# Will this change to a Trainium2 kernel pass its check?

The kernel runs 3 model parts in a row (ast, sdxl, stablelm) on the 8 cores of one Trainium2 chip. It is written with Tile and Bass and kept as a source tree under src/, which a build step joins into one file. The check builds it, runs it in the instruction-level simulator with the race detector on, and compares the outputs with a reference. The source before the change passes.

## The change

~~~diff
--- a/src/ast/attention.py
+++ b/src/ast/attention.py
@@ -2,11 +2,9 @@
 from src.common import norm, selfattention
 from src.common.env import BF16, F32, P, TOK
 from src.common.headsplit import HALF
-def run(env, i, x, stats, cols, late, rows, bias, loads, waiting):
+def run(env, i, x, stats, cols, late, rows, bias, waiting):
     mem, w = env.mem, {n: env.ins["ast_w_" + n][i] for n in ("q", "k", "v", "o", "up", "down")}
     own, weights = selfattention.load(env, SPLIT, KT, w["q"], w["k"], w["v"]), {}
-    if loads:
-        loads()
     hT = mem.tile("hT", [P, 2, KT, HALF], BF16)
     norm.to_features(env, x, D, stats, EPS, lambda: cols["g_a"], lambda: cols["b_a"], hT[:].rearrange("p a k t -> p k a t"), busy=9 if i else 4)
     bias.ready()
@@ -14,7 +12,7 @@
         weights["o"] = env.stream.load(w["o"], O_CUTS, run=1)
         weights["up"] = env.stream.load(w["up"], UP_CUTS[: EARLY[i]])
     x, stats = selfattention.run(
-        env, SPLIT, hT, x, KT, own, weights, mem.tile("x_mid", [TOK, D], F32), rows["o"], busy=(12, 10)[i], bias=bias, bias_v=lambda: late["b_v"], loads=(load,), waiting=waiting)
+        env, SPLIT, hT, x, KT, own, weights, mem.tile("x_mid", [TOK, D], F32), rows["o"], busy=(12, 20)[i], bias=bias, bias_v=lambda: late["b_v"], loads=(load,), waiting=waiting)
     weights["up"].pieces += env.stream.load(w["up"], UP_CUTS[EARLY[i] :]).pieces
     weights["down"] = env.stream.load(w["down"], DOWN_CUTS, run=1)
     return x, stats, weights
--- a/src/ast/layer.py
+++ b/src/ast/layer.py
@@ -40,9 +40,9 @@
         self.early, self.late = Layered(vectors.early, i), Layered(vectors.late, i)
         self.rows = {n[2:]: row[i] for n, row in vectors.rows.items()}
         self.bias = Biases(vectors, i)
-    def attention(self, x, stats, loads=None, waiting=None):
+    def attention(self, x, stats, waiting=None):
         self.env.mem.scope = self.scope
-        return attention.run(self.env, self.i, x, stats, self.early, self.late, self.rows, self.bias, loads, waiting)
+        return attention.run(self.env, self.i, x, stats, self.early, self.late, self.rows, self.bias, waiting)
     def ffn(self, x, stats, weights, out, again=None):
         self.env.mem.scope = self.scope
         return ffn.run(self.env, self.i, x, stats, weights, self.late, self.rows, out, again)
--- a/src/common/norm.py
+++ b/src/common/norm.py
@@ -20,19 +20,21 @@
         nc.scalar.activation(rstd[:], mv[:, 1:2], ACT.Ln, bias=env.epsilon(eps, self.t))
         nc.scalar.activation(rstd[:], rstd[:], ACT.Exp, scale=-0.5)
         return mv[:, 0:1], rstd[:]
-def turned(env, x, d, stats, eps, finish, busy=8):
+def turned(env, x, d, stats, eps, finish, busy=8, work=None):
     nc, mem = env.nc, env.mem
-    keep_warm(env, busy)
     mean, rstd = stats.finish(eps)
     kt, t = d // P, x.shape[0]
     z = mem.tile("z", [t, d], BF16)
     nc.vector.tensor_scalar(z[:], x[:, :d], mean, rstd, op0=ALU.subtract, op1=ALU.mult)
+    if work:
+        work()
+    keep_warm(env, busy)
     banks = [mem.bank([P, -(-kt // 2), t], BF16) for _ in range(2)]
     for k in range(kt):
         nc.tensor.transpose(banks[k % 2][:, k // 2, :], z[:, k::kt], env.ident[:t, :t])
     for k in range(kt):
         finish(k, banks[k % 2][:, k // 2, :])
-def to_features(env, x, d, stats, eps, gain, bias, out, busy=8):
+def to_features(env, x, d, stats, eps, gain, bias, out, busy=8, work=None):
     def finish(k, ps):
         g, b = gain()[:, k : k + 1], bias()[:, k : k + 1]
         if len(out.shape) == 4:
@@ -41,5 +43,5 @@
             env.nc.scalar.activation(out[:, k], ps, ACT.Identity, scale=g, bias=b)
         else:
             env.nc.vector.tensor_scalar(out[:, k], ps, g, b, op0=ALU.mult, op1=ALU.add)
-    turned(env, x, d, stats, eps, finish, busy)
+    turned(env, x, d, stats, eps, finish, busy, work)
 
--- a/src/schedule.py
+++ b/src/schedule.py
@@ -29,7 +29,7 @@
     x, stats, weights = asts[0].attention(x, stats, waiting=lambda: consts.build_late(env))
     mem.scope = "ast0"
     x, stats = asts[0].ffn(x, stats, weights, mem.tile("x_end", [TOK, AST_D], F32))
-    x, stats, weights = asts[1].attention(x, stats, loads=lambda: sdxl.scoped(sdxl.source.load), waiting=lambda: sdxl.scoped(sdxl.source.make))
+    x, stats, weights = asts[1].attention(x, stats)
     lm.scoped(lm.tables.prepare)
     mem.scope = "ast"
     y0 = mem.tile("y0", [TOK, SDXL_D], BF16)
--- a/src/sdxl/cross_attention.py
+++ b/src/sdxl/cross_attention.py
@@ -5,8 +5,9 @@
     mem = env.mem
     w_o = env.stream.load(env.ins["sdxl_w_co"], SQUARE_CUTS)
     hT = mem.tile("hT", [P, KT, TOK], BF16)
-    norm.to_features(env, x, D, stats, EPS, lambda: cols["g_c"], lambda: cols["b_c"], hT, busy=11)
+    norm.to_features(env, x, D, stats, EPS, lambda: cols["g_c"], lambda: cols["b_c"], hT, busy=0, work=source.make)
     qkv.queries(env, w_q, hT, KT, 0)
+    source.turn_keys()
     mix = mem.tile("mix", [TOK, D], BF16)
     crossattend.cross_attend(env, HEADS, source.key, source.value, mix, lambda: qkv.queries(env, w_q, hT, KT, 1))
     mixT = mem.tile("mixT", [P, KT, TOK], BF16)
--- a/src/sdxl/layer.py
+++ b/src/sdxl/layer.py
@@ -10,18 +10,11 @@
         self.env = env
         self.cols = Columns(env, small, pick("g_a", "b_a", "g_c", "b_c", "g_m", "b_m"), pick("b_gate", "b_up"))
         self.rows = {n: row[0] for n, row in rows(env, small, "rows", pick("b_o", "b_co", "b_down")).items()}
-    def scoped(self, work):
-        before, self.env.mem.scope = self.env.mem.scope, "sdxl"
-        work()
-        self.env.mem.scope = before
     def run(self, x, stats, out, at_queries, next_layer):
         env, cols, rows, self.env.mem.scope = self.env, self.cols, self.rows, "sdxl"
         env.nc.vector.tensor_copy(x[:, AST_D:], x[:, : D - AST_D])
         own = selfattention.load(env, SPLIT, KT, *(env.ins["sdxl_w_" + n] for n in "qkv"))
-        def waiting():
-            self.source.turn_keys()
-            at_queries()
-        x, stats, w_cq = self_attention.run(env, x, stats, own, cols, rows["b_o"], waiting)
+        x, stats, w_cq = self_attention.run(env, x, stats, own, self.source, cols, rows["b_o"], at_queries)
         x, stats = cross_attention.run(env, x, stats, w_cq, self.source, cols, rows["b_co"])
         return ffn.run(env, x, stats, cols, rows["b_down"], out, *next_layer)
 
--- a/src/sdxl/memory.py
+++ b/src/sdxl/memory.py
@@ -19,7 +19,7 @@
             ps = self.env.mem.bank([P, 8, P], BF16, ring="spare")
             for k in range(8):
                 self.env.nc.tensor.transpose(ps[:, k, :], self.src[:, k0 + k :: MEM_KT], self.env.ident[:])
-            self.env.copy(self.memT[:, k0 : k0 + 8, :], ps[:], "act" if k0 else "dve")
+            self.env.copy(self.memT[:, k0 : k0 + 8, :], ps[:], "act")
     def product(self, name, region):
         ps, own = self.env.mem.bank([P, MINE], F32, ring="spare"), self.env.mem.tile("own_c" + name, [P, MINE], BF16)
         for k in range(MEM_KT):
--- a/src/sdxl/plan.py
+++ b/src/sdxl/plan.py
@@ -5,8 +5,8 @@
     table = (
         ("cols", 4 * 70, 1, "setup", "sdxl.gate_up"), ("direct", 2 * 60, 1, "setup", "sdxl.norm"), ("packed", 2 * P, 1, "setup", "sdxl.norm"),
         ("rows", 2 * D, 1, "setup", "sdxl.down"),
-        ("mem_in", 2 * MEM_D, 1, "ast0.up", "ast1.norm"), ("memT", 2 * MEM_D, 1, "ast1.norm", "ast1.norm"),
-        ("own_ck", D // 4, 1, "ast1.norm", "ast1.attend"), ("own_cv", D // 4, 1, "ast1.norm", "ast1.attend"), ("mem_kT", 2 * D, 1, "sdxl.qkv", "sdxl.cross"),
+        ("mem_in", 2 * MEM_D, 1, "sdxl.qkv", "sdxl.cq"), ("memT", 2 * MEM_D, 1, "sdxl.cq", "sdxl.cq"),
+        ("own_ck", D // 4, 1, "sdxl.cq", "sdxl.cross"), ("own_cv", D // 4, 1, "sdxl.cq", "sdxl.cross"), ("mem_kT", 2 * D, 1, "sdxl.cq", "sdxl.cross"),
         ("x_self", 4 * D, 1, "sdxl.out", "sdxl.co"), ("x_cross", 4 * D, 1, "sdxl.co", "sdxl.down"),
         ("z", 2 * D, 1, "sdxl.norm", "sdxl.gate_up"), ("hT", 2 * KT * TOK, 1, "sdxl.norm", "sdxl.gate_up"),
         ("flat", KT * CORES * TOK, 2, "sdxl.qkv", "sdxl.qkv"), ("kept", 2 * CORES * TOK, 1, "sdxl.qkv", "sdxl.qkv"),
--- a/src/sdxl/self_attention.py
+++ b/src/sdxl/self_attention.py
@@ -2,12 +2,13 @@
 from src.common.env import BF16, F32, P, TOK
 from src.common.headsplit import HALF
 from src.sdxl.config import D, EPS, KT, O_CUTS, SPLIT, SQUARE_CUTS
-def run(env, x, stats, own, cols, row, waiting):
+def run(env, x, stats, own, source, cols, row, waiting):
     mem, weights = env.mem, {}
     hT = mem.tile("hT", [P, 2, KT, HALF], BF16)
     norm.to_features(env, x, D, stats, EPS, lambda: cols["g_a"], lambda: cols["b_a"], hT[:].rearrange("p a k t -> p k a t"))
     def load():
         weights["o"] = env.stream.load(env.ins["sdxl_w_o"], O_CUTS, run=1)
+        source.load()
         weights["cq"] = env.stream.load(env.ins["sdxl_w_cq"], SQUARE_CUTS)
     x, stats = selfattention.run(
         env, SPLIT, hT, x, KT, own, weights, mem.tile("x_self", [TOK, D], F32), row, busy=24, loads=(load,), waiting=waiting)
~~~

## Review

The change moves the loading and making of the memory keys and values from the second AST layer to the SDXL layer. What do load, make, turn_keys, key and value in src/sdxl/memory.py do, and which tiles and queues do they touch?

~~~text
$ cat -n src/sdxl/memory.py | sed -n '1,70p'
1	from src.common.env import BF16, CORES, F32, HEAD, P
2	from src.sdxl.config import D, MEM_D, MEM_KT
3	MINE = D // CORES
4	PAIRS = D // P
5	class Memory:
6	    def __init__(self, env):
7	        self.env = env
8	    def load(self):
9	        env = self.env
10	        self.w = {n: env.stream.load(env.ins["sdxl_w_c" + n], [(0, MEM_KT, 0, MINE)]) for n in "kv"}
11	        self.src = env.mem.tile("mem_in", [P, MEM_D], BF16)
12	        env.nc.sync.dma_start(out=self.src[:], in_=env.ins["sdxl_mem"][:, :])
13	    def make(self):
14	        self.turn()
15	        self.keys, self.values = (self.product(n, region) for n, region in (("k", "r3a"), ("v", "r3b")))
16	    def turn(self):
17	        self.memT = self.env.mem.tile("memT", [P, MEM_KT, P], BF16)
18	        for k0 in range(0, MEM_KT, 8):
19	            ps = self.env.mem.bank([P, 8, P], BF16, ring="spare")
20	            for k in range(8):
21	                self.env.nc.tensor.transpose(ps[:, k, :], self.src[:, k0 + k :: MEM_KT], self.env.ident[:])
22	            self.env.copy(self.memT[:, k0 : k0 + 8, :], ps[:], "act" if k0 else "dve")
23	    def product(self, name, region):
24	        ps, own = self.env.mem.bank([P, MINE], F32, ring="spare"), self.env.mem.tile("own_c" + name, [P, MINE], BF16)
25	        for k in range(MEM_KT):
26	            self.env.nc.tensor.matmul(ps[:], lhsT=self.memT[:, k, :], rhs=self.w[name].at(k, 0, MINE), start=k == 0, stop=k == MEM_KT - 1)
27	        self.env.nc.scalar.copy(own[:], ps[:])
28	        out = self.env.net.region(region, D)
29	        self.env.net.gather(out.rearrange("p (r f) -> p r f", r=CORES), own[:], "R p f -> S p R f")
30	        return out
31	    def turn_keys(self):
32	        self.kT = self.env.mem.tile("mem_kT", [P, PAIRS, P], BF16)
33	        for g, m0 in enumerate(range(0, PAIRS, PAIRS // 2)):
34	            ps = self.env.mem.bank([P, PAIRS // 2, P], BF16, ring="spare")
35	            for m in range(PAIRS // 2):
36	                self.env.nc.tensor.transpose(ps[:, m, :], self.keys[:, (m0 + m) * P : (m0 + m + 1) * P], self.env.ident[:])
37	            self.env.copy(self.kT[:, m0 : m0 + PAIRS // 2], ps[:], ("dve", "act")[g])
38	    def key(self, pair):
39	        return self.kT[:, pair, :]
40	    def value(self, h):
41	        return self.values[:, h * HEAD : (h + 1) * HEAD]
~~~

The change edits the lifetimes of mem_in, memT, own_ck, own_cv and mem_kT. Which tiles does src/sdxl/plan.py list, and in which phases does each live?

~~~text
$ cat -n src/sdxl/plan.py | sed -n '1,60p'
1	from src.common.env import CORES, P, TOK
2	from src.sdxl.config import D, KT, MEM_D, MINE, SPLIT
3	STAGES = ["sdxl." + s for s in ("norm", "qkv", "attend", "out", "cq", "cross", "co", "gate_up", "down")]
4	def buffers():
5	    table = (
6	        ("cols", 4 * 70, 1, "setup", "sdxl.gate_up"), ("direct", 2 * 60, 1, "setup", "sdxl.norm"), ("packed", 2 * P, 1, "setup", "sdxl.norm"),
7	        ("rows", 2 * D, 1, "setup", "sdxl.down"),
8	        ("mem_in", 2 * MEM_D, 1, "ast0.up", "ast1.norm"), ("memT", 2 * MEM_D, 1, "ast1.norm", "ast1.norm"),
9	        ("own_ck", D // 4, 1, "ast1.norm", "ast1.attend"), ("own_cv", D // 4, 1, "ast1.norm", "ast1.attend"), ("mem_kT", 2 * D, 1, "sdxl.qkv", "sdxl.cross"),
10	        ("x_self", 4 * D, 1, "sdxl.out", "sdxl.co"), ("x_cross", 4 * D, 1, "sdxl.co", "sdxl.down"),
11	        ("z", 2 * D, 1, "sdxl.norm", "sdxl.gate_up"), ("hT", 2 * KT * TOK, 1, "sdxl.norm", "sdxl.gate_up"),
12	        ("flat", KT * CORES * TOK, 2, "sdxl.qkv", "sdxl.qkv"), ("kept", 2 * CORES * TOK, 1, "sdxl.qkv", "sdxl.qkv"),
13	        ("kT", 2 * CORES * TOK, 2, "sdxl.qkv", "sdxl.attend"), ("values", 12 * SPLIT.width, 1, "sdxl.qkv", "sdxl.attend"), ("p", 2 * CORES * TOK, 4, "sdxl.attend", "sdxl.attend"),
14	        ("full", 12 * SPLIT.own, 1, "sdxl.attend", "sdxl.out"), ("shared", 6 * 64, 1, "sdxl.attend", "sdxl.out"),
15	        ("p4", 2 * 4 * P, 3, "sdxl.cross", "sdxl.cross"), ("pT4", 2 * 4 * TOK, 3, "sdxl.cross", "sdxl.cross"),
16	        ("mix", 2 * D, 1, "sdxl.attend", "sdxl.co"), ("mixT", 2 * KT * TOK, 1, "sdxl.attend", "sdxl.co"),
17	        ("hid", 2 * MINE // P * CORES * TOK, 1, "sdxl.gate_up", "sdxl.down"),
18	        ("gelu", 4 * 4 * TOK, 3, "sdxl.gate_up", "sdxl.gate_up"),
19	        ("part", 2 * 6 * 512, 2, "sdxl.down", "sdxl.down"), 
20	    )
21	    return {("sdxl", name): rest for name, *rest in table}
~~~

Those lines show that make gathers the keys into region r3a and the values into r3b, and that the plan lists 27 kinds of tile and nine sdxl stages. Where are all regions, sends, gathers and scatters in src/, so that the complete list of users of r3a and r3b is seen?

~~~text
$ grep -rnE 'region|\.gather\(|\.scatter\(|\.send\(|\.arrived|"r[0-9]|exchanges|behind' src
src/sdxl/config.py:23:DOWN_PLACES = ("r0a", "r0b", "r1a")
src/sdxl/memory.py:15:        self.keys, self.values = (self.product(n, region) for n, region in (("k", "r3a"), ("v", "r3b")))
src/sdxl/memory.py:23:    def product(self, name, region):
src/sdxl/memory.py:28:        out = self.env.net.region(region, D)
src/sdxl/memory.py:29:        self.env.net.gather(out.rearrange("p (r f) -> p r f", r=CORES), own[:], "R p f -> S p R f")
src/sdxl/ffn.py:6:PLACES = ("r2a", "r2b")
src/common/spreadffn.py:12:        half = env.net.region(places[a], CORES * kt * HALF).rearrange("p (r f) -> p r f", r=CORES)
src/common/spreadffn.py:13:        arrival = env.net.gather(half, hT[:, a].rearrange("p k t -> p (k t)"), "R p f -> S p R f", arrival)
src/common/spreadffn.py:60:        got[b] = env.net.region(places[b], CORES * (n1 - n0), rows=TOK).rearrange("p (r d) -> p r d", r=CORES)
src/common/spreadffn.py:61:        env.net.scatter(got[b], part[:], "R (S j) i d -> S (i j) R d", j=16)
src/common/selfattention.py:31:        arrival = back.send(name, tile)
src/common/plan.py:13:REGIONS = {"r0a": 8192, "r0b": 8192, "r1a": 4096, "r2a": 7680, "r2b": 7680} | {"r1b": 4096, "r3a": 4096, "r3b": 2560, "r4": 1024}
src/common/headsplit.py:6:HALVES = ("r0a", "r0b")
src/common/headsplit.py:7:FULL, SHARED = "r1b", "r4"
src/common/headsplit.py:40:            "full": env.net.region(FULL, CORES * split.own, rows=TOK).rearrange("t (r d) -> t r d", r=CORES),
src/common/headsplit.py:41:            "shared": env.net.region(SHARED, CORES * HEAD, rows=HALF).rearrange("t (r d) -> t r d", r=CORES),
src/common/headsplit.py:44:        return self.env.net.scatter(self.landed[name], mixed[:], "R (S j) i d -> S (i j) R d", j=16)
src/common/exchange.py:5:    def __init__(self, env, stack, regions, results, exchanges):
src/common/exchange.py:7:        self.tiles = {name: env.mem.tile(name, [P, size // 2], BF16) for name, size in regions.items()}
src/common/exchange.py:10:        self.cc = stack.enter_context(env.tc.collective(replica_groups=GROUPS, shared_outs=outs, sems=exchanges))
src/common/exchange.py:12:    def region(self, name, n, at=0, rows=P):
src/common/exchange.py:14:    def send(self, out, own, behind=None, **pattern):
src/common/exchange.py:17:        if behind is not None:
src/common/exchange.py:18:            after(self.env, self.cc.last_trigger, behind)
src/common/exchange.py:22:    def gather(self, out, own, pattern, behind=None, **sizes):
src/common/exchange.py:23:        return self.arrived(*self.send(out, own, behind, repeat=pattern, sizes=sizes or None))
src/common/exchange.py:24:    def scatter(self, out, own, pattern, behind=None, **sizes):
src/common/exchange.py:25:        return self.arrived(*self.send(out, own, behind, rearrange=pattern, sizes=sizes or None))
src/common/exchange.py:26:    def result(self, name, y, out, behind=None, parts=1):
src/common/exchange.py:30:            self.gather(every[:, part], y[:, part], "R p f -> S (R p) f", behind)
src/stablelm/enter.py:13:            half = env.net.region(("r2a", "r2b")[g], CORES * HALF * OWN).rearrange("p (r f) -> p r f", r=CORES)
src/stablelm/enter.py:14:            arrivals.append(env.net.gather(half, zT[:, g * HALF : (g + 1) * HALF, :].rearrange("p k t -> p (k t)"), "R p f -> S p R f", arrivals[0] if g else None))
src/stablelm/enter.py:18:    slices = env.net.region("r1b", D, rows=TOK).rearrange("p (r c) -> p r c", r=CORES)
src/stablelm/enter.py:19:    env.net.scatter(slices, x[:], "R p (S c) -> S p R c", arrivals[1])
src/stablelm/attention.py:128:        part = env.net.region(("r0a", "r0b", "r1a")[i], CORES * PAIRS * (n1 - n0)).rearrange("p (r f) -> p r f", r=CORES)
src/stablelm/attention.py:129:        env.net.gather(part, units.own[i][:].rearrange("p m t -> p (m t)"), "R p f -> S p R f")
src/stablelm/qkv.py:28:            self.did("product", u, last, self.s.pe, self.acc[u], self.w, *(self.env.net.tiles[r] for r in ("r2a", "r2b")))
src/stablelm/out.py:18:        every = env.net.region(("r2a", "r2b", "r3a")[i], D, rows=n).rearrange("p (r c) -> p r c", r=CORES)
src/stablelm/out.py:19:        env.net.gather(every, own[:n], "R p c -> S p R c")
~~~

The grep shows the memory tensors in r3a and r3b, with stablelm/out.py lines 18 and 19 as the other place that gathers into r3a; src/common/plan.py line 13 gives its size. In what order do the layers run in src/schedule.py?

~~~text
$ cat -n src/schedule.py | sed -n '1,47p'
1	from src.ast import layer as ast_layer
2	from src.ast.config import D as AST_D
3	from src.common import acttables, consts, plan
4	from src.common.arena import Arena
5	from src.common.env import BF16, F32, SBUF_BYTES, TOK, Env
6	from src.common.exchange import Net
7	from src.common.small import Small
8	from src.common.stream import Stream
9	from src.sdxl import layer as sdxl_layer
10	from src.sdxl.config import D as SDXL_D
11	from src.stablelm import layer as stablelm_layer
12	from src.stablelm.config import D as LM_D
13	def run(stack, tc, ins, outs):
14	    env = Env(tc, ins, outs)
15	    mem = env.mem = Arena(stack, tc, plan.buffers(), plan.stages(), plan.LATE)
16	    env.stream = Stream(env, mem.early_end, SBUF_BYTES)
17	    env.net = Net(env, stack, plan.REGIONS, plan.RESULTS, plan.EXCHANGES)
18	    env.pid = env.nc.sync.partition_id()
19	    stack.enter_context(tc.manual_schedule())
20	    acttables.use(env, acttables.EXP)
21	    first, rest, others = Small(env, "small0"), Small(env, "small1"), Small(env, "small2")
22	    consts.build(env)
23	    x, stats = ast_layer.enter(env)
24	    vectors = ast_layer.Vectors(env, first, rest)
25	    sdxl, lm = sdxl_layer.Layer(env, others), stablelm_layer.Layer(env, others)
26	    asts = [ast_layer.Layer(env, i, vectors) for i in range(2)]
27	    env.stream.between = {1: rest} | {4 + i: group for i, group in enumerate(others.split(2))}
28	    lm.folded.clear()
29	    x, stats, weights = asts[0].attention(x, stats, waiting=lambda: consts.build_late(env))
30	    mem.scope = "ast0"
31	    x, stats = asts[0].ffn(x, stats, weights, mem.tile("x_end", [TOK, AST_D], F32))
32	    x, stats, weights = asts[1].attention(x, stats, loads=lambda: sdxl.scoped(sdxl.source.load), waiting=lambda: sdxl.scoped(sdxl.source.make))
33	    lm.scoped(lm.tables.prepare)
34	    mem.scope = "ast"
35	    y0 = mem.tile("y0", [TOK, SDXL_D], BF16)
36	    for cols in (sdxl.cols, lm.cols):
37	        cols.get(next(iter(cols.at)))
38	    _, stats = asts[1].ffn(x, stats, weights, y0, again=(slice(0, 384), slice(384, 512)))
39	    mem.scope = "lm"
40	    y1 = mem.tile("x2", [TOK, LM_D], BF16)
41	    def at_gates(arrival):
42	        lm.scoped(lm.load_rest)
43	        env.net.result("y0", y0[:, :AST_D], outs[0], arrival)()
44	    stats = sdxl.run(
45	        y0, stats, y1, at_queries=lambda: lm.scoped(lm.tables.build),
46	        next_layer=(lambda: lm.scoped(lm.load_first), at_gates, lambda: lm.scoped(lm.fold_first), lm.aside))
47	    lm.run(y1, stats, lambda arrival: env.net.result("y1", y1[:, :SDXL_D], outs[1], arrival, parts=2))
~~~

What do the constants of src/common/plan.py say on regions, exchanges and stages?

~~~text
$ cat -n src/common/plan.py | sed -n '1,24p'
1	from src.ast import plan as ast_plan
2	from src.common.env import P
3	from src.sdxl import plan as sdxl_plan
4	from src.stablelm import plan as stablelm_plan
5	SHARED = {
6	    "ident": (2 * P, 1), "eps": (64, 2), "ones": (2 * 3 * 96, 1), "one": (2, 1), "fuel": (2 * 512, 1), "stats": (6 * 4 * 5, 2), "mv": (8, 4), "rstd": (4, 4),
7	    "top": (32, 6), "sums": (32, 4), "inv": (32, 4),
8	}
9	UNTIL = {
10	    "queries": (2 * 10 * 2 * 96, 1, "sdxl.cross"), "pT": (2 * 6 * P, 3, "sdxl.attend"),
11	    "both": (12, 1, "sdxl.attend"), "mine": (8, 1, "sdxl.attend"), "units": (2 * 15 * P, 1, "sdxl.attend"),
12	}
13	REGIONS = {"r0a": 8192, "r0b": 8192, "r1a": 4096, "r2a": 7680, "r2b": 7680} | {"r1b": 4096, "r3a": 4096, "r3b": 2560, "r4": 1024}
14	LATE = "sdxl.gate_up"
15	RESULTS = {"y0": (768, 768), "y1": (768, 1280)}
16	EXCHANGES = 36
17	def stages():
18	    return ["setup", *ast_plan.STAGES, *sdxl_plan.STAGES, *stablelm_plan.STAGES]
19	def buffers():
20	    order = stages()
21	    out = {("", name): (size, copies, order[0], order[-1]) for name, (size, copies) in SHARED.items()}
22	    out |= {("", name): (size, copies, order[0], last) for name, (size, copies, last) in UNTIL.items()}
23	    out |= {("", name): (size, 1, order[0], order[-1]) for name, size in REGIONS.items()}
24	    return out | ast_plan.buffers() | sdxl_plan.buffers() | stablelm_plan.buffers()
~~~

How does src/common/arena.py hand out a tile or a bank of ring spare?

~~~text
$ cat -n src/common/arena.py | sed -n '1,56p'
1	ALIGN = 64
2	BANK = 2048
3	RINGS = {
4	    "one": (0, 1, 2, 3, 4, 5, 6, 7),
5	    "scores": (0, 2), "turned": (4, 5), "mixed": (6, 7),
6	    "second": (4, 5),
7	    "spare": (0, 1, 2, 3),
8	    "cross": (0, 1, 2), "cross_turned": (4, 5), "cross_mixed": (6, 7),
9	    "lm_product": (0, 1, 2, 3, 4, 5), "lm_turn": (6, 7),
10	    "lm_scores": (0, 1), "lm_turned": (2, 3), "lm_mixed": (4, 5), "lm_out": (6, 7),
11	}
12	def place(buffers, stages, late):
13	    at = {name: i for i, name in enumerate(stages)}
14	    placed, offsets, ends = [], {}, []
15	    is_late = lambda key: at[buffers[key][2]] >= at[late]
16	    for key in sorted(buffers, key=lambda key: (is_late(key), -buffers[key][0])):
17	        if is_late(key) and not ends:
18	            ends.append(max(o + n for o, n, _, _ in placed))
19	        size, copies, first, last = buffers[key]
20	        size = -(-size // ALIGN) * ALIGN
21	        born, dies = at[first], at[last]
22	        assert born <= dies, key
23	        offsets[key] = []
24	        for _ in range(copies):
25	            taken = sorted((o, o + n) for o, n, b, d in placed if b <= dies and born <= d)
26	            spot = 0
27	            for lo, hi in taken:
28	                if spot + size <= lo:
29	                    break
30	                spot = max(spot, hi)
31	            placed.append((spot, size, born, dies))
32	            offsets[key].append(spot)
33	    return offsets, ends[0], max(o + n for o, n, _, _ in placed)
34	class Arena:
35	    def __init__(self, stack, tc, buffers, stages, late):
36	        self.offsets, self.early_end, self.late_end = place(buffers, stages, late)
37	        self.limits = {key: entry[0] for key, entry in buffers.items()}
38	        self.turn, self.ring_turn = dict.fromkeys(self.offsets, 0), dict.fromkeys(RINGS, 0)
39	        self.scope = ""
40	        self.pool = stack.enter_context(tc.sbuf_pool(name="arena", bufs=1))
41	        self.psum = stack.enter_context(tc.psum_pool(name="banks", bufs=1))
42	    def tile(self, name, shape, dtype):
43	        key = (self.scope, name) if (self.scope, name) in self.offsets else ("", name)
44	        size = 4 if "32" in str(dtype) else 2
45	        for n in shape[1:]:
46	            size *= n
47	        assert size <= self.limits[key], (key, size, self.limits[key])
48	        spots = self.offsets[key]
49	        self.turn[key] += 1
50	        return self.pool.tile(shape, dtype, name=name, offset=spots[(self.turn[key] - 1) % len(spots)])
51	    def bank_at(self, shape, dtype, place):
52	        return self.psum.tile(shape, dtype, name="bank%d" % place, offset=BANK * place)
53	    def bank(self, shape, dtype, ring="one"):
54	        places = RINGS[ring]
55	        self.ring_turn[ring] += 1
56	        return self.psum.tile(shape, dtype, name=ring, offset=BANK * places[(self.ring_turn[ring] - 1) % len(places)])
~~~

In src/common/stream.py, how does a load claim space?

~~~text
$ cat -n src/common/stream.py | sed -n '1,80p'
1	from src.common.env import BF16, P
2	from src.common.order import after
3	ALIGN = 64
4	class Weight:
5	    def __init__(self, pieces):
6	        self.pieces, self.given = pieces, []
7	    def at(self, k, c0, c1, step=1):
8	        for (k0, k1, n0, n1), view, _ in self.pieces:
9	            if k0 <= k < k1 and n0 <= c0 and c1 <= n1:
10	                return view[:, k - k0, c0 - n0 : c1 - n0 : step]
11	        raise KeyError((k, c0, c1))
12	    def slots(self, c0, c1):
13	        return [slot for (_, _, n0, n1), _, slot in self.pieces if n0 < c1 and c0 < n1]
14	    def finished(self, column):
15	        ready = [slot for (_, _, _, n1), _, slot in self.pieces if n1 <= column and slot not in self.given]
16	        self.given += ready
17	        return ready
18	class Own:
19	    def __init__(self, slot, views):
20	        self.slot, self.views = slot, views
21	    def at(self, name, k):
22	        return self.views[name][:, k, :]
23	class Stream:
24	    def __init__(self, env, base, end, in_flight=4):
25	        self.env, self.base, self.end, self.head = env, base, end, base
26	        self.sems = [env.tc.alloc_semaphore("stream%d" % i) for i in range(in_flight)]
27	        self.count, self.gates, self.between = 0, [], {}
28	    def place(self, size):
29	        size = -(-size // ALIGN) * ALIGN
30	        if self.head + size > self.end:
31	            self.head = self.base
32	        at, self.head = self.head, self.head + size
33	        return at
34	    def narrow(self, base):
35	        self.base, self.head = base, max(self.head, base)
36	    def issue(self, slot, copies):
37	        env, sem = self.env, self.sems[self.count % len(self.sems)]
38	        self.count += 1
39	        with env.tc.tile_critical(name="stream", done={(sem, 16 * len(copies)): [slot[:]]}):
40	            for marker in self.gates:
41	                after(env, env.tc.active_crit_inst, marker)
42	            for out, src in copies:
43	                env.nc.sync.dma_start(out=out, in_=src).then_inc(sem, 16)
44	        self.gates = []
45	        if self.count in self.between:
46	            self.between.pop(self.count).issue(env.nc.sync)
47	    def slot(self, *shape):
48	        n = 2
49	        for size in shape:
50	            n *= size
51	        return self.env.mem.pool.tile([P, *shape], BF16, name="w", offset=self.place(n))
52	    def load(self, dram, cuts, run=None):
53	        kt = dram.shape[0] // P
54	        run = run or kt
55	        tiled = dram.rearrange("(r p i) n -> p r i n", p=P, i=run)
56	        pieces = []
57	        for k0, k1, n0, n1 in cuts:
58	            slot = self.slot((k1 - k0) * (n1 - n0))
59	            if run == kt:
60	                view, src = slot[:].rearrange("p (k n) -> p k n", k=k1 - k0), tiled[:, 0, k0:k1, n0:n1]
61	            else:
62	                view, src = slot[:].rearrange("p (r i n) -> p r i n", i=run, n=n1 - n0), tiled[:, k0 // run : k1 // run, :, n0:n1]
63	            self.issue(slot, [(view, src)])
64	            pieces.append(((k0, k1, n0, n1), slot[:].rearrange("p (k n) -> p k n", k=k1 - k0), slot))
65	        return Weight(pieces)
66	    def load_own(self, kt, parts):
67	        widths = {name: sum(src.shape[1] for src in sources) for name, sources in parts.items()}
68	        slot, views, copies, at = self.slot(kt * sum(widths.values())), {}, [], 0
69	        for name, sources in parts.items():
70	            views[name], c = slot[:, at : at + kt * widths[name]].rearrange("p (k n) -> p k n", k=kt), 0
71	            at += kt * widths[name]
72	            for src in sources:
73	                copies.append((views[name][:, :, c : c + src.shape[1]], src.rearrange("(p k) n -> p k n", k=kt)))
74	                c += src.shape[1]
75	        self.issue(slot, copies)
76	        return Own(slot, views)
77	    def load_again(self, dram, full, kt, n):
78	        slot, rest = self.slot(kt, n), dram.shape[0] - full * kt
79	        self.env.nc.gpsimd.memset(slot[64:], 0.0)
80	        self.issue(slot, [
~~~

Stream loads claim a rotating interval, so a load may claim the bytes of weights not yet read. Hazards so far: w_co claiming the bytes of the memory weights, new neighbours of mem_in, memT, own_ck, own_cv and mem_kT, spare banks 0 to 3 against live banks, and gather order and r3a or r3b overwrites. Which constants of src/sdxl/config.py fix the widths and cuts that the stream sums need?

~~~text
$ cat -n src/sdxl/config.py | sed -n '1,23p'
1	from src.common.headsplit import Split
2	D = 1280
3	KT = D // 128
4	HEADS = 20
5	HIDDEN = 5120
6	MINE = HIDDEN // 8
7	MEM_D = 2048
8	MEM_KT = MEM_D // 128
9	EPS = 1e-5
10	ARRIVAL = 22
11	SPLIT = Split(2)
12	EIGHTHS = ("core_a", "core_b", "hbm")
13	SHARDS = {
14	    "sdxl_w_gate": (None, EIGHTHS), "sdxl_b_gate": (EIGHTHS,),
15	    "sdxl_w_up": (None, EIGHTHS), "sdxl_b_up": (EIGHTHS,),
16	    "sdxl_w_down": (EIGHTHS, None), "sdxl_w_ck": (None, EIGHTHS), "sdxl_w_cv": (None, EIGHTHS),
17	}
18	O_CUTS = [(0, 4, 0, D), (4, 8, 0, D), (8, 10, 0, D)]
19	SQUARE_CUTS = [(0, KT, 0, D // 2), (0, KT, D // 2, D)]
20	UP_CUTS = [(0, 5, 0, MINE), (5, 10, 0, MINE)]
21	DOWN_CUTS = [(0, 3, 0, D), (3, 5, 0, D)]
22	DOWN_BLOCKS = [(0, 512), (512, 1024), (1024, 1280)]
23	DOWN_PLACES = ("r0a", "r0b", "r1a")
~~~

What are SBUF_BYTES and copy in src/common/env.py?

~~~text
$ cat -n src/common/env.py | sed -n '1,34p'
1	from concourse import mybir
2	F32 = mybir.dt.float32
3	BF16 = mybir.dt.bfloat16
4	ALU = mybir.AluOpType
5	ACT = mybir.ActivationFunctionType
6	AXIS = mybir.AxisListType
7	CORES = 8
8	P = 128
9	TOK = 96
10	HEAD = 64
11	SBUF_BYTES = 212736
12	class Env:
13	    def __init__(self, tc, ins, outs):
14	        self.tc, self.nc, self.outs = tc, tc.nc, outs
15	        self.ins = {name: handle[:] for name, handle in ins.items()}
16	        self.ident = self.pid = None
17	        self.mem = None
18	        self.stream = None
19	        self.net = None
20	        self.epsilons, self.semaphores = {}, {}
21	    def semaphore(self, name):
22	        if name not in self.semaphores:
23	            self.semaphores[name] = self.tc.alloc_semaphore("steps_" + name)
24	        return self.semaphores[name]
25	    def copy(self, out, in_, engine):
26	        if engine == "act":
27	            return self.nc.scalar.copy(out, in_)
28	        return self.nc.vector.tensor_copy(out, in_)
29	    def epsilon(self, eps, t):
30	        if eps not in self.epsilons:
31	            tile = self.mem.tile("eps", [P, 1], F32)
32	            self.nc.vector.memset(tile[:], eps)
33	            self.epsilons[eps] = tile
34	        return self.epsilons[eps][:t, :]
~~~

What does src/common/qkv.py allocate and write for each half of the queries?

~~~text
$ cat -n src/common/qkv.py | sed -n '1,8p'
1	from src.common import project
2	from src.common.env import ALU, HEAD
3	def queries(env, w, hT, kt, g):
4	    half = kt // 2
5	    ps, _ = project.columns_out(env, w, hT, kt, g * half, (g + 1) * half, ring=("one", "second")[g])
6	    for head in range(2):
7	        rows = slice(HEAD * head, HEAD * head + HEAD)
8	        env.nc.vector.tensor_scalar(env.queries[rows, g * half : (g + 1) * half, head, :], ps[rows], 0.125, None, op0=ALU.mult)
~~~

Which LM tiles live in SDXL stages according to src/stablelm/plan.py?

~~~text
$ cat -n src/stablelm/plan.py | sed -n '1,19p'
1	from src.common.env import P, TOK
2	from src.stablelm.config import D, KT, MINE, OWN, PAIRS, SRC, TILES, WIDE
3	STAGES = ["lm." + s for s in ("norm", "qkv", "attend")]
4	def buffers():
5	    setup = "ast1.up"
6	    table = (
7	        ("cols", 4 * 6, 1, "setup", "lm.qkv"), ("packed", 2 * P, 1, "setup", "lm.qkv"), ("bias", 4 * 6, 1, "sdxl.gate_up", "lm.qkv"),
8	        ("g_b", 2 * 4 * KT, 1, "setup", "lm.qkv"), ("gains", 4 * 2 * KT, 1, "sdxl.gate_up", "lm.qkv"),
9	        ("folded", 2 * 3 * KT * MINE, 1, "sdxl.gate_up", "lm.qkv"), ("scaled", 4 * MINE, 3, "sdxl.gate_up", "lm.qkv"),
10	        ("pick", 2 * (2 * P + OWN), 1, setup, "lm.attend"), ("swap", 2 * P, 1, setup, "lm.qkv"), ("mask32", 4 * P, 1, setup, "sdxl.norm"), ("mask", 2 * P, 1, setup, "lm.attend"),
11	        ("cosT", 2 * WIDE, 1, setup, "lm.qkv"), ("sinT", 2 * WIDE, 1, setup, "lm.qkv"), ("angles", 128, 1, "setup", "sdxl.norm"), ("wide", 16 * P, 1, setup, "sdxl.cq"),
12	        ("x2", 2 * D, 1, "sdxl.down", "lm.attend"), ("z", 2 * SRC, 1, "lm.norm", "lm.norm"), ("zT", 2 * KT * OWN, 1, "lm.norm", "lm.qkv"),
13	        ("plain", 2 * WIDE, 3, "lm.qkv", "lm.qkv"), ("by_cos", 2 * WIDE, 3, "lm.qkv", "lm.qkv"), ("by_sin", 2 * WIDE, 3, "lm.qkv", "lm.qkv"),
14	        ("qT_rot", 2 * PAIRS * WIDE, 1, "lm.qkv", "lm.attend"), ("kT_rot", 2 * PAIRS * WIDE, 1, "lm.qkv", "lm.attend"),
15	        ("values", 2 * len(TILES) * MINE, 1, "lm.qkv", "lm.attend"),
16	        ("p1", 4 * 320, 3, "lm.attend", "lm.attend"), ("pT1", 4 * len(TILES) * P, 2, "lm.attend", "lm.attend"), ("mix4", 2 * MINE, 2, "lm.attend", "lm.attend"),
17	        ("mixT_own", 2 * PAIRS * P, 3, "lm.attend", "lm.attend"), ("y2_own", 2 * MINE, 3, "lm.attend", "lm.attend"),
18	    )
19	    return {("lm", name): rest for name, *rest in table}
~~~

Only the second query half names ring second; the LM plan ends mask32 and angles at sdxl.norm, while mem_in is now claimed from sdxl.qkv before the tables are built. Which operations in src/stablelm/tables.py read mask32 and angles, in prepare or in build?

~~~text
$ cat -n src/stablelm/tables.py | sed -n '1,48p'
1	from src.common.env import ALU, BF16, F32, P, TOK
2	from src.stablelm.config import NEVER, OWN, TOKENS, TURN, WIDE
3	class Tables:
4	    def __init__(self, env, small):
5	        self.env, self.angles = env, env.mem.tile("angles", [TOK, 4, 2, TURN], BF16)
6	        whole = TOKENS // TOK
7	        for j, name in enumerate(("stablelm_cos", "stablelm_sin")):
8	            src = env.ins[name]
9	            small.add(self.angles, self.angles[:, :whole, j, :], src[: TOK * whole, :].rearrange("(i t) c -> t i c", t=TOK))
10	            small.add(self.angles, self.angles[: TOKENS - TOK * whole, whole, j, :], src[TOK * whole :, :])
11	    def prepare(self):
12	        env, nc, mem = self.env, self.env.nc, self.env.mem
13	        self.pick = mem.tile("pick", [TOK, P + OWN + P], BF16)
14	        nc.gpsimd.memset(self.pick[:], 0.0)
15	        nc.gpsimd.affine_select(
16	            out=self.pick[:], in_=self.pick[:], compare_op=ALU.not_equal, fill=1.0, base=2 * P - 1, pattern=[[-2, P + OWN + P]], channel_multiplier=1)
17	        self.swap = mem.tile("swap", [P, P], BF16)
18	        nc.gpsimd.memset(self.swap[:], 0.0)
19	        for at in (0, 64):
20	            nc.gpsimd.tensor_copy(self.swap[:, at : at + TURN], env.ident[:, at + TURN : at + 2 * TURN])
21	            nc.gpsimd.tensor_copy(self.swap[:, at + TURN : at + 2 * TURN], env.ident[:, at : at + TURN])
22	        mask = mem.tile("mask32", [P, P], F32)
23	        nc.gpsimd.memset(mask[:], 0.0)
24	        nc.gpsimd.affine_select(out=mask[:], in_=mask[:], compare_op=ALU.is_ge, fill=NEVER, base=0, pattern=[[-1, P]], channel_multiplier=1)
25	        self.mask = mem.tile("mask", [P, P], BF16)
26	        nc.gpsimd.tensor_copy(self.mask[:], mask[:])
27	        self.wide = mem.tile("wide", [TOK, 4, 2, P], BF16)
28	        nc.gpsimd.memset(self.wide[:, :, 0, :], 1.0)
29	        nc.gpsimd.memset(self.wide[:, :, 1, :], 0.0)
30	        last = TOKENS % TOK
31	        for tiles, n in ((slice(0, 3), TOK), (slice(3, 4), last)):
32	            for at in (0, 64):
33	                cos, sin = self.angles[:n, tiles, 0, :], self.angles[:n, tiles, 1, :]
34	                for half in (0, TURN):
35	                    nc.gpsimd.tensor_copy(self.wide[:n, tiles, 0, at + half : at + half + TURN], cos)
36	                nc.gpsimd.tensor_copy(self.wide[:n, tiles, 1, at : at + TURN], sin)
37	                nc.gpsimd.tensor_scalar(self.wide[:n, tiles, 1, at + TURN : at + 2 * TURN], sin, -1.0, None, op0=ALU.mult)
38	    def build(self):
39	        env, nc, mem = self.env, self.env.nc, self.env.mem
40	        self.cos, self.sin = mem.tile("cosT", [P, WIDE], BF16), mem.tile("sinT", [P, WIDE], BF16)
41	        nc.vector.memset(self.cos[:, TOKENS:], 0.0)
42	        nc.vector.memset(self.sin[:, TOKENS:], 0.0)
43	        for j, out in enumerate((self.cos, self.sin)):
44	            ps = mem.bank([P, 4, TOK], BF16)
45	            for i in range(4):
46	                n = min(TOKENS - TOK * i, TOK)
47	                nc.tensor.transpose(ps[:, i, :n], self.wide[:n, i, j, :], env.ident[:n, :n])
48	            nc.vector.tensor_copy(out[:, :TOKENS], ps[:].rearrange("p i t -> p (i t)")[:, :TOKENS])
~~~

In src/stablelm/tables.py angles and mask32 are read in prepare alone, and build reads wide, so mem_in over their bytes follows those reads. The release of own_ck and own_cv is not shown; that point stays open with a low weight. Does the changed kernel pass the check?

## Verdict

1. The change loads mem_in, ck and cv between o and cq in SDXL self-attention, and calls make and turn_keys around the first query half in cross attention.
2. Arena: plan.py places mem_in in sdxl.qkv to cq, memT in cq, mem_kT in cq to cross, matching those calls. angles and mask32, dead after sdxl.norm, are read in tables.prepare; build reads wide, alive until sdxl.cq.
3. Stream: before, ck and cv were read in ast1. Now w_co is claimed before make reads them. Claims from ck to the end of co are 2*5120 + 2*25600 = 61440 bytes; a wrap wastes less than 12800. The stream's interval runs from the early end that arena.py places to 212736; it is likely wide enough for these claims, so that w_co shares no bytes with ck and cv.
4. Banks: turn, product and turn_keys use spare banks 0 to 3; to_features claims its banks after work, and queries copies its bank out before turn_keys.
5. Exchange: in the grep, r3b has no other user and r3a is reused in stablelm/out.py, after later exchanges that depend on cross attention.
6. Open, low weight: release of own_ck and own_cv after their sends.

Forecast: passes.

## The check

~~~text
tile_stack_ast_sdxl_stablelm.py: 45 modules, 1727 lines
Relative error of output 0 in the simulator: 3.851e-03
Relative error of output 1 in the simulator: 4.680e-03
Relative error of output 2 in the simulator: 4.831e-03
1 passed
~~~

## What the pass rests on

The check agreed: the changed kernel passed. The choice under study is the first stage of mem_in in src/sdxl/plan.py, which keeps it off the bytes of flat. Which lines in lib say how the scheduler treats a claim on bytes whose older tile is still to be read?

~~~text
$ grep -rnE 'waiting for tile slot|overlapping tile|released? (after|when|once)|last (use|reader|access)|offset=' lib/concourse/tile_rust.pyi
(nothing)
~~~

Which lines of docs describe offset, release and deadlock of tile slots?

~~~text
$ grep -rnE 'offset=|tile slot|[Dd]eadlock' docs
(library or docs, not printed)
~~~

The grep in lib/concourse/tile_rust.pyi found nothing; the one in docs pointed to docs/trainium-docs/programming-models/02-tile.md, lines 48, 62 and 206, on offset tiles and on slots freed too late in an engine's order. For whom does the first write of an overlapping offset tile wait, in the full text of line 48 and the lines after it?

~~~text
$ cat -n docs/trainium-docs/programming-models/02-tile.md | sed -n '46,64p'
(library or docs, not printed)
~~~

The page says that a first write on shared bytes waits for the last use of the tile written earlier there. mem_in is loaded before the flat tiles are claimed and read after them. Does the build still find an order when the plan lets mem_in begin only at sdxl.cq, so that it shares bytes with flat?

The first stage of mem_in, sdxl.qkv in src/sdxl/plan.py line 8, keeps it off the bytes of the two flat tiles. With sdxl.cq, arena.place no longer counts flat as a neighbour of mem_in, so the two are likely to share bytes. source.load writes mem_in before the projections; flat then has to wait for the last read of mem_in, the transposes in turn, which stand on the tensor engine after the projections that read flat. That is a cycle, so the build should stop with a deadlock.

~~~diff
--- a/src/sdxl/plan.py
+++ b/src/sdxl/plan.py
@@ -5,7 +5,7 @@
     table = (
         ("cols", 4 * 70, 1, "setup", "sdxl.gate_up"), ("direct", 2 * 60, 1, "setup", "sdxl.norm"), ("packed", 2 * P, 1, "setup", "sdxl.norm"),
         ("rows", 2 * D, 1, "setup", "sdxl.down"),
-        ("mem_in", 2 * MEM_D, 1, "sdxl.qkv", "sdxl.cq"), ("memT", 2 * MEM_D, 1, "sdxl.cq", "sdxl.cq"),
+        ("mem_in", 2 * MEM_D, 1, "sdxl.cq", "sdxl.cq"), ("memT", 2 * MEM_D, 1, "sdxl.cq", "sdxl.cq"),
         ("own_ck", D // 4, 1, "sdxl.cq", "sdxl.cross"), ("own_cv", D // 4, 1, "sdxl.cq", "sdxl.cross"), ("mem_kT", 2 * D, 1, "sdxl.cq", "sdxl.cross"),
         ("x_self", 4 * D, 1, "sdxl.out", "sdxl.co"), ("x_cross", 4 * D, 1, "sdxl.co", "sdxl.down"),
         ("z", 2 * D, 1, "sdxl.norm", "sdxl.gate_up"), ("hT", 2 * KT * TOK, 1, "sdxl.norm", "sdxl.gate_up"),
~~~

A deadlock is likely at the build, before any core runs: Tile's scheduler should report tile slots or releases in a cycle between mem_in and a flat tile of the SDXL projections.

~~~text
tile_stack_ast_sdxl_stablelm.py: 45 modules, 1727 lines
E   concourse.bass_interp.DeadlockException: Deadlock detected!
E   Tile flat_2068 (needed by I-5021, InstRemoteWaitInc from src/common/section.py:28) is waiting for a slot of tag 'offset=31744 bytes=7680 bufs=1 align_bytes=32' of pool 'arena' (bufs=1); live tiles on the bytes of that tag's free slots: mem_in_2012.
E   If tiles on the same bytes must be live at the same time, give one of them other bytes, for example with offset= or a larger ring window.
Core 0 deadlocked waiting for tile slot flat_2068 (space=SB, bytes=983040, tag=Some("offset=31744 bytes=7680 bufs=1 align_bytes=32_arena_95")) in I-5021
(cores stuck: [0]; every core's waits and its program are in check.log)
1 failed
~~~

## Why

The changed kernel passed with mem_in planned from sdxl.qkv to sdxl.cq; flat lives in sdxl.qkv, so arena.place gives the two separate bytes. With only the first stage moved to sdxl.cq, Tile's scheduler stopped the build in a deadlock: flat_2068 waited for a slot on whose bytes mem_in_2012 was live. source.load writes mem_in in SDXL self-attention, but its last reads, the transposes in turn, come only in cross attention, after the stage of flat. The runs do not isolate the stream margins, banks, exchanges or the release of own_ck and own_cv. In these runs, mem_in, when written before the SDXL flat tiles and read after them, passed with sdxl.qkv in its planned lifetime and deadlocked at the build on flat's bytes without it.

Read before the verdict: src/sdxl/memory.py:1-70, src/sdxl/plan.py:1-60, src/schedule.py:1-47, src/common/plan.py:1-24, src/common/arena.py:1-56, src/common/stream.py:1-80, src/sdxl/config.py:1-23, src/common/env.py:1-34, src/common/qkv.py:1-8, src/stablelm/plan.py:1-19, src/stablelm/tables.py:1-48.
